# Will this change to a Trainium2 kernel pass its check?

The kernel runs 4 model parts in a row (aimv2, gmlpb, mamba370, rnnt) on the 8 cores of one Trainium2 chip. It is written with Tile and Bass and kept as a source tree under src/, which a build step joins into one file. The check builds it, runs it in the instruction-level simulator with the race detector on, and compares the outputs with a reference. The source before the change passes.

## The change

~~~diff
--- a/src/rnnt/mlp.py
+++ b/src/rnnt/mlp.py
@@ -17,9 +17,9 @@
         if out is xb:
             norm = layer_norm(env, banks, h[:], xb[:], [env.tile(f"r_ln_{n}") for n in ("c", "sq", "rs")], DK, D)
             next(norm)
-            bg("c", "sum3")
+            bg("y2", "half1 7")
             next(norm)
-            bg("c", "sum6")
+            bg("c", "sum4")
     for _ in norm:
         pass
     for d in range(DK):
@@ -28,6 +28,8 @@
         else:
             nc.vector.tensor_scalar(out=h[:, d, :], in0=h[:, d, :], scalar1=col("g_m", d), scalar2=col("b_m", d), op0=ALU.mult, op1=ALU.add)
     up(env, prm, h, hid, [banks.tile([128, T]) for _ in range(4)])
+    bg("y2", "rows")
+    env.outbox[2].store([lambda t: t[:, :]])
     bg("c", "rows1")
     for d in range(DK):
         ps = banks.tile([128, T])
--- a/src/rnnt/recur.py
+++ b/src/rnnt/recur.py
@@ -31,8 +31,8 @@
         old = state[:]
         if i < 9:
             bg("c", f"down{i + 1}" if i < 8 else "part_sent")
-        if i > 6:
-            bg("y2", ("half1 2", "half1 5", "rows")[i - 7])
+        if i > 7:
+            bg("y2", ("half1 2", "half1 5")[i - 8])
     use(env, LOG_EXP)
     return trail
 
--- a/src/schedule.py
+++ b/src/schedule.py
@@ -66,6 +66,5 @@
                 pass
             bg.add("y2", mamba.rest())
             rnnt.recur()
-            env.outbox[2].store([lambda t: t[:, :]])
             rnnt.finish()
 
~~~

## Review

The change moves background steps of the y2 stream from src/rnnt/recur.py into src/rnnt/mlp.py, drops the c call for sum3 there, puts sum4 in the place of sum6 and moves the store of env.outbox[2] there. What does src/schedule.py set up around rnnt.recur and rnnt.finish?

~~~text
$ cat -n src/schedule.py | sed -n '1,75p'
1	from itertools import chain, zip_longest
2	from concourse import mybir
3	from src.aimv2 import plan as aimv2_plan
4	from src.aimv2.emit import boxes
5	from src.aimv2.stages import Aimv2
6	from src.common import consts, vectors
7	from src.common.background import Background, warm
8	from src.common.env import Env
9	from src.common.exchange import Exchange
10	from src.common.pipeline import Pipeline
11	from src.common.sends import Outbox
12	from src.common.stream import Stream
13	from src.gmlpb import plan as gmlpb_plan
14	from src.gmlpb.stages import Gmlpb
15	from src.mamba370 import plan as mamba_plan
16	from src.mamba370.stages import Mamba
17	from src.rnnt import plan as rnnt_plan
18	from src.rnnt.stages import Rnnt
19	E = mybir.EngineType
20	STAGES = "start a_norm a_qkv a_att a_oproj a_mlp a_mlp2 a_mlp3 a_down g_in g_spat g_out m_in m_mix m_out r_in r_rec r_mlp end".split()
21	REMOTE = "got_ab got_c h2_ab part_got0 part_got1 g_side_all g_got h2_c_all m_h_all m_x_rows m_got sums_c".split()
22	def run(tc, ins, outs):
23	    bufs = consts.BUFS | aimv2_plan.bufs() | gmlpb_plan.bufs() | mamba_plan.bufs() | rnnt_plan.bufs()
24	    with Env(tc, ins, outs, STAGES, bufs) as env:
25	        env.stream, env.background, env.pipeline = Stream(env), Background(), Pipeline(env)
26	        env.y0_boxes, env.outbox = boxes(env), {i: Outbox(env, f"y{i}", outs[i][:, :]) for i in (1, 2, 3)}
27	        bg = env.background
28	        env.exchange = Exchange(env, REMOTE, [o.box for o in (*env.y0_boxes.values(), *env.outbox.values())], 20)
29	        with env.exchange.open(), tc.manual_schedule(engines={E.PE, E.Activation, E.DVE, E.SP, E.Pool}):
30	            vectors.clear_rows(env, ("aimv2", "gmlpb", "mamba", "rnnt", "long_row", "short_row", "tiny_row"))
31	            env.consts = consts.Consts(env)
32	            aimv2, gmlpb, mamba, rnnt = Aimv2(env), Gmlpb(env), Mamba(env), Rnnt(env)
33	            aimv2.attend(gmlpb.prm.load_early, lambda: [layer.prm.load_small() for layer in (gmlpb, mamba, rnnt)])
34	            gmlpb.prm.gains((5, 6, 7))
35	            aimv2.cross()
36	            stores = list(gmlpb.prm.turn_pos(range(4), (4, 5, 6, 7)))
37	            for keep in stores + list(gmlpb.prm.turn_pos((4, 5), (4, 5))):
38	                keep()
39	            gmlpb.prm.vec.turn(6)
40	            for half in (1, 0):
41	                gmlpb.prm.load_in(half)
42	            aimv2.tp.load_up()
43	            bg.add("rest", aimv2.rest())
44	            early = mamba.prm.prepare(3)
45	            aimv2.feed_forward({0: lambda: next(early), 10: lambda: next(early)})
46	            gmlpb.prm.load_out()
47	            gmlpb.norm()
48	            gmlpb.project()
49	            mamba.prm.load()
50	            gmlpb.spatial(lambda: mamba.prm.fold("conv", slice(0, 512)))
51	            gmlpb.finish(lambda: mamba.prm.fold("gate", slice(512, 768)))
52	            mamba.enter(gmlpb.rows)
53	            aimv2.tp.load_down()
54	            rnnt.prm.fetch("w_in")
55	            bg("c", "silu1")
56	            mamba.scan()
57	            rnnt.prm.fetch("w_back")
58	            bg("c", "silu2")
59	            gmlpb.emit()
60	            aimv2.first_rows()
61	            bg.finish("rest")
62	            mamba.finish()
63	            rnnt.prm.fetch("w_o")
64	            stores = chain(*(box.thirds() for box in (env.y0_boxes["ab", 0], env.y0_boxes["ab", 1], env.outbox[1])))
65	            for _ in zip_longest(rnnt.prm.fetch_slowly("w_mup", "w_mdown"), stores):
66	                pass
67	            bg.add("y2", mamba.rest())
68	            rnnt.recur()
69	            env.outbox[2].store([lambda t: t[:, :]])
70	            rnnt.finish()
~~~

The change edits two marker calls and inserts a y2 marker call and a store in src/rnnt/mlp.py. What do the lines around them allocate, read and write?

~~~text
$ cat -n src/rnnt/mlp.py | sed -n '1,70p'
1	from src.common.arena import BF16
2	from src.common.env import ACT, ALU
3	from src.common.norms import layer_norm
4	from src.common.tokens import seq_parts
5	from src.rnnt.config import D, DK, HT, T
6	def mlp(env, prm, trail):
7	    nc, col, banks, bg = env.nc, prm.vec.col, env.banks([0, 1, 2, 3]), env.background
8	    x, xb, h, hid, y3T = (env.tile(n) for n in ("r_x", "r_xb", "r_h", "r_hid", "y3T"))
9	    flat = trail[:].rearrange("p k i j -> p k (i j)")
10	    ps = banks.tile([128, DK, T])
11	    for d in range(DK):
12	        for k in range(DK):
13	            nc.tensor.matmul(ps[:, d, :], prm.w_o[:, k, 128 * d : 128 * d + 128], flat[:, k, :], start=k == 0, stop=k == DK - 1)
14	    for out in (xb, x):
15	        for d in range(DK):
16	            nc.vector.scalar_tensor_tensor(out=out[:, d, :], in0=ps[:, d, :], scalar=col("b_o", d), in1=env.y2T[:, d, :T], op0=ALU.add, op1=ALU.add)
17	        if out is xb:
18	            norm = layer_norm(env, banks, h[:], xb[:], [env.tile(f"r_ln_{n}") for n in ("c", "sq", "rs")], DK, D)
19	            next(norm)
20	            bg("c", "sum3")
21	            next(norm)
22	            bg("c", "sum6")
23	    for _ in norm:
24	        pass
25	    for d in range(DK):
26	        if d % 2:
27	            nc.scalar.activation(out=h[:, d, :], in_=h[:, d, :], func=ACT.Identity, scale=col("g_m", d), bias=col("b_m", d))
28	        else:
29	            nc.vector.tensor_scalar(out=h[:, d, :], in0=h[:, d, :], scalar1=col("g_m", d), scalar2=col("b_m", d), op0=ALU.mult, op1=ALU.add)
30	    up(env, prm, h, hid, [banks.tile([128, T]) for _ in range(4)])
31	    bg("c", "rows1")
32	    for d in range(DK):
33	        ps = banks.tile([128, T])
34	        for k in range(HT):
35	            nc.tensor.matmul(ps[:], prm.w_mdown[:, k, 128 * d : 128 * d + 128], hid[:, k, :], start=k == 0, stop=k == HT - 1)
36	        nc.vector.scalar_tensor_tensor(out=y3T[:, d, :], in0=ps[:], scalar=col("b_mdown", d), in1=x[:, d, :], op0=ALU.add, op1=ALU.add)
37	    return y3T
38	def up(env, prm, h, hid, tiles):
39	    nc, col = env.nc, prm.vec.col
40	    def product(m):
41	        def run(ps):
42	            for k in range(DK):
43	                ins = nc.tensor.matmul(ps[:], prm.w_mup[:, k, 128 * m : 128 * m + 128], h[:, k, :], start=k == 0, stop=k == DK - 1)
44	            return ins
45	        return run
46	    def copy(m):
47	        if m % 2:
48	            return lambda eng, ps: eng.activation(out=hid[:, m, :], in_=ps[:], func=ACT.Relu, bias=col("b_mup", m))
49	        return lambda eng, ps: eng.tensor_scalar(out=hid[:, m, :], in0=ps[:], scalar1=col("b_mup", m), scalar2=0.0, op0=ALU.add, op1=ALU.max)
50	    env.pipeline.run("mup", tiles, [(("dve", "act")[m % 2], product(m), copy(m)) for m in range(HT)], [h, hid, prm.w_mup, prm.vec.cols])
51	def emit(env, y3T, aside):
52	    nc, ps, y = env.nc, env.bank(0, [T, DK, 128], BF16), env.tile("y3")
53	    for d in range(DK):
54	        nc.tensor.transpose(out=ps[:, d, :], in_=y3T[:, d, :], identity=env.consts.ident[:])
55	    nc.vector.tensor_copy(out=y[:], in_=ps[:].rearrange("p k d -> p (k d)"))
56	    parts = seq_parts(y)
57	    env.outbox[3].send(parts, own=False)
58	    env.outbox[3].store([], parts)
59	    aside()
60	    env.outbox[3].store([lambda t: t[:, :].rearrange("(i s) d -> i s d", s=48)[:, 6:, :]])
~~~

Hazards to check: banks used by y2 inside layer_norm, the y2T the mlp reads at line 16, the outbox store order, and the marker sequence. How does Background advance a stream to a marker?

~~~text
$ cat -n src/common/background.py | sed -n '1,60p'
1	class Background:
2	    def __init__(self):
3	        self.chains, self.passed = {}, {}
4	    def add(self, name, gen):
5	        self.chains.setdefault(name, []).append(gen)
6	        self.passed.setdefault(name, [])
7	    def step(self, name):
8	        chain = self.chains.get(name, [])
9	        while chain:
10	            try:
11	                self.passed[name].append(next(chain[0]))
12	                return self.passed[name][-1]
13	            except StopIteration:
14	                chain.pop(0)
15	    def __call__(self, name, last):
16	        assert last not in self.passed[name], f"{name}: {last} is behind {self.passed[name][-1]}"
17	        while (at := self.step(name)) != last:
18	            assert at is not None, f"{name} has no step {last}: {self.passed[name]}"
19	    def finish(self, name):
20	        while self.step(name) is not None:
21	            pass
22	def warm(env, n, bank=7):
23	    ps = env.bank(bank, [128, 512])
24	    for i in range(n):
25	        env.nc.tensor.matmul(ps[:], env.consts.ident[:], env.consts.tri[:], start=i == 0, stop=i == n - 1)
~~~

src/schedule.py line 67 adds mamba.rest as the y2 stream. What does mamba.rest yield?

~~~text
$ cat -n src/mamba370/stages.py | sed -n '1,80p'
1	from src.mamba370.conv import conv
2	from src.mamba370.decay import Decay
3	from src.mamba370.mix import Mix
4	from src.mamba370.norm_in import norm_in
5	from src.mamba370.out import OutProj, emit
6	from src.mamba370.params import Params
7	from src.mamba370.project import Project
8	from src.mamba370.spread import own_columns, spread
9	class Mamba:
10	    def __init__(self, env):
11	        self.env, self.prm = env, Params(env)
12	    def enter(self, rows):
13	        env, self.h_all = self.env, self.env.exchange.tiles["m_h_all"]
14	        h, sent = norm_in(env)
15	        env.exchange.broadcast(self.h_all[:], h[:], repeat="R p k n -> S p R k n")
16	        env.stream.hold(sent)
17	        rows()
18	        for part in range(2):
19	            self.prm.load_out(part)
20	        self.rows = spread(env, env.y1)
21	    def scan(self):
22	        env, prm = self.env, self.prm
23	        p = Project(env, prm, self.h_all)
24	        p.step_sizes()
25	        for c in (2, 3):
26	            p.channels(c)
27	        d = Decay(env, prm, p.dt)
28	        for c in (0, 1):
29	            p.channels(c)
30	        d.by_row()
31	        for c in (2, 3, 0, 1):
32	            conv(env, prm, p.u, c)
33	        d.later()
34	        m = Mix(env, prm, p, d)
35	        p.banks = env.banks([0, 1])
36	        for c in (4, 5):
37	            p.channels(c)
38	        m.pairs()
39	        m.exponents(0)
40	        m.values()
41	        m.exponents(1)
42	        m.heads()
43	        self.got = env.exchange.tiles["m_got"]
44	        env.exchange.broadcast(self.got[:], m.send[:], rearrange="R p S c n -> S p R c n")
45	        env.stream.hold(m.sent)
46	        self.x = own_columns(env, self.rows, 6)
47	    def finish(self):
48	        self.out = OutProj(self.env, self.prm, self.got, self.x)
49	        for _ in self.out.half(0):
50	            pass
51	        self.env.y2T = self.out.y2T
52	    def rest(self):
53	        yield from self.out.half(1)
54	        emit(self.env, self.env.y2T)
55	        yield "rows"
~~~

Background steps in program order to the named marker, and mamba.rest passes on the steps of OutProj.half(1), then runs emit and yields rows. What are the markers, banks, and tiles of OutProj.half and emit?

~~~text
$ cat -n src/mamba370/out.py | sed -n '1,80p'
1	from src.common.arena import BF16
2	from src.common.env import ALU
3	from src.common.norms import rms_scale
4	from src.common.tables import LOG_EXP, use
5	from src.common.tokens import A, seq_parts
6	from src.mamba370.config import DK, INNER, OUT
7	KT = INNER // 128
8	class OutProj:
9	    def __init__(self, env, prm, got, x):
10	        self.env, self.prm, self.x, self.y2T = env, prm, x, env.tile("y2T")
11	        sq, self.rs = env.tile("m_sq"), env.tile("m_rs_o")
12	        flat, self.scaled = got[:].rearrange("p r c n -> p (r c) n"), env.tile("m_scaled")
13	        use(env, LOG_EXP)
14	        gains = prm.vec.cols[:, prm.vec.base["g_o"] : prm.vec.base["g_o"] + KT]
15	        env.nc.vector.tensor_tensor(out=self.scaled[:], in0=flat, in1=gains.unsqueeze(2).to_broadcast([128, KT, A]), op=ALU.mult)
16	        rms_scale(env, env.bank(0, [128, A])[:], sq[:], self.rs[:], flat, KT, INNER)
17	    def half(self, j):
18	        nc, ps, y = self.env.nc, self.env.bank(1 if j == 0 else 7, [128, DK, A]), self.env.tile("m_y")
19	        for d in range(DK):
20	            at = 128 * (DK * j + d)
21	            for k in range(KT):
22	                nc.tensor.matmul(ps[:, d, :], self.prm.w_o[k][:, at : at + 128], self.scaled[:, k, :], start=k == 0, stop=k == KT - 1)
23	                if k % 8 == 7:
24	                    yield f"half{j} {2 * d + k // 8}"
25	        ins = nc.vector.tensor_tensor(out=y[:], in0=ps[:], in1=self.rs[:].unsqueeze(1).to_broadcast([128, DK, A]), op=ALU.mult)
26	        if j == 0:
27	            self.env.stream.hold(ins)
28	        nc.vector.tensor_tensor(out=self.y2T[:, DK * j : DK * j + DK, :], in0=y[:], in1=self.x[:], op=ALU.add)
29	def emit(env, y2T):
30	    nc, ps, y = env.nc, env.bank(7, [A, OUT // 128, 128], BF16), env.tile("y2")
31	    for d in range(OUT // 128):
32	        nc.tensor.transpose(out=ps[:, d, :], in_=y2T[:, d, :], identity=env.consts.ident[:])
33	    nc.scalar.copy(out=y[:], in_=ps[:].rearrange("p k d -> p (k d)"))
34	    env.outbox[2].send(seq_parts(y))
~~~

The mlp reads or writes r_x, r_h, r_hid and the r_ln tiles while y2 half 1 may still be live after the change. Which stages does the memory plan state for each rnnt tile?

~~~text
$ grep -rnE . src/rnnt/plan.py
1:from src.common import vectors
2:from src.common.arena import BF16, F32, Buf
3:from src.rnnt.config import D, DK, HID, HT, SEQS, STEPS, T
4:def bufs():
5:    b = vectors.bufs("rnnt", 32, "a_norm", "r_in", "end")
6:    for key, k, n, born, dies in (("w_in", DK, 1536, "m_in", "r_in"), ("w_back", DK, 1536, "m_mix", "r_rec"), ("w_o", DK, D, "m_out", "end"), ("w_mup", DK, HID, "m_out", "end"), ("w_mdown", HT, D, "m_out", "end")):
7:        b[f"r_{key}"] = Buf([128, k, n], BF16, born, dies)
8:    for key in ("state", "r", "z", "n", "d"):
9:        b[f"r_{key}"] = Buf([128, DK, SEQS], F32, "r_rec", "r_rec", 2)
10:    for gate in "rz":
11:        b[f"r_drive_{gate}"] = Buf([128, 2, STEPS, DK, SEQS], BF16, "r_in", "r_rec")
12:    return b | {
13:        "r_h0": Buf([SEQS, D], BF16, "a_norm", "r_in"),
14:        "r_h0T": Buf([128, DK, SEQS], BF16, "r_in", "r_rec"),
15:        "r_trail": Buf([128, DK, STEPS, SEQS], BF16, "r_rec", "end"),
16:        "r_x": Buf([128, DK, T], F32, "r_mlp", "end"),
17:        "r_xb": Buf([128, DK, T], BF16, "r_mlp", "r_mlp"),
18:        "r_h": Buf([128, DK, T], BF16, "r_mlp", "r_mlp"),
19:        "r_hid": Buf([128, HT, T], BF16, "r_mlp", "end"),
20:        "r_ln_c": Buf([128, DK, T], BF16, "r_mlp", "r_mlp"),
21:        "r_ln_sq": Buf([128, DK, T], BF16, "r_mlp", "r_mlp"),
22:        "r_ln_rs": Buf([128, T], F32, "r_mlp", "r_mlp"),
23:        "y3T": Buf([128, DK, T], BF16, "r_mlp", "end"),
24:        "y3": Buf([T, D], BF16, "r_mlp", "end"),
25:    }
~~~

OutProj and emit use mamba tiles whose life now runs into the r_mlp code. Until which stage does each mamba tile live?

~~~text
$ grep -rnE . src/mamba370/plan.py
1:from src.common import vectors
2:from src.common.arena import BF16, F32, Buf
3:from src.mamba370.config import DK, MYH, OUT, PACK, T, TAPS, TILES, VAL, W_O, WIDTH
4:def bufs():
5:    sp = {f"m_sp{i}": Buf([128, TILES, MYH], F32, "m_in", "m_in") for i in range(2)}
6:    return sp | vectors.bufs("mamba", 40, "a_norm", "a_oproj", "r_rec") | {
7:        "m_raw": Buf([128, 2, DK, WIDTH], BF16, "g_in", "g_out"),
8:        "m_raw_dt": Buf([128, 2, DK, MYH], BF16, "a_norm", "m_in"),
9:        "m_low_dt": Buf([128, DK, MYH], F32, "a_oproj", "a_mlp2", 2),
10:        "m_low": Buf([128, 512], F32, "g_spat", "g_out", 2),
11:        "m_w_conv": Buf([128, DK, 512], BF16, "g_spat", "m_in"),
12:        "m_w_gate": Buf([128, DK, 256], BF16, "g_spat", "m_in"),
13:        "m_w_dt": Buf([128, DK, MYH], BF16, "a_oproj", "m_in"),
14:        "m_diag": Buf([128, 4, TAPS, 128], BF16, "a_oproj", "m_in"),
15:        "m_heads": Buf([128, 3, MYH], F32, "a_oproj", "m_mix"),
16:        "tiny_row": Buf([128, 3 * MYH], BF16, "start", "m_in"),
17:        "m_skip": Buf([128, 2, 128], BF16, "a_oproj", "m_mix"),
18:        "m_w_o0": Buf([128, W_O[0], OUT], BF16, "m_in", "r_rec"),
19:        "m_w_o1": Buf([128, W_O[1], OUT], BF16, "m_in", "r_rec"),
20:        "m_h_sq": Buf([128, DK, 64], BF16, "m_in", "m_in"),
21:        "m_rs": Buf([128, 64], F32, "m_in", "m_in"),
22:        "m_h": Buf([128, DK, 64], BF16, "m_in", "m_in"),
23:        "m_h_all": Buf([128, 8, DK, 64], BF16, "start", "m_in"),
24:        "m_x_rows": Buf([64, 512], BF16, "start", "m_out"),
25:        "m_u": Buf([128, 4, 3 + T], BF16, "m_in", "m_mix"),
26:        "m_gate": Buf([128, 2, T], BF16, "m_in", "m_mix"),
27:        "m_dt": Buf([128, TILES, MYH], F32, "m_in", "m_mix"),
28:        "m_da": Buf([128, TILES, MYH], BF16, "m_in", "m_mix"),
29:        "m_run_r": Buf([128, TILES, MYH], F32, "m_in", "m_mix"),
30:        "m_cb": Buf([128, PACK], BF16, "m_in", "m_mix"),
31:        "m_vdt": Buf([128, TILES, VAL], BF16, "m_in", "m_mix"),
32:        "m_after": Buf([128, MYH, TILES, 128], BF16, "m_in", "m_mix"),
33:        "m_fade": Buf([128, PACK], BF16, "m_mix", "m_mix", 3),
34:        "m_send": Buf([128, 8, 2, 64], BF16, "m_mix", "m_out"),
35:        "m_got": Buf([128, 8, 2, 64], BF16, "start", "r_rec"),
36:        "m_scaled": Buf([128, 16, 64], BF16, "m_out", "r_rec"),
37:        "m_sq": Buf([128, 16, 64], BF16, "m_out", "m_out"),
38:        "m_rs_o": Buf([128, 64], F32, "m_out", "r_rec"),
39:        "m_x": Buf([128, DK, 64], BF16, "m_mix", "r_rec"),
40:        "m_y": Buf([128, 4, 64], F32, "m_out", "r_rec", 2),
(43 lines in all)
~~~

The plan lets m_w_o0, m_w_o1, m_scaled, m_rs_o, m_x and m_y die at r_rec, while r_x, r_h, r_hid, y3T and the r_ln tiles are born at r_mlp, yet half1 6, half1 7 and the rows step now run in mlp. May the arena place these on shared bytes?

~~~text
$ cat -n src/common/arena.py | sed -n '1,80p'
1	from dataclasses import dataclass
2	from math import prod
3	from concourse import mybir
4	BF16, F32 = mybir.dt.bfloat16, mybir.dt.float32
5	LIMIT, BANK = 208 * 1024, 2048
6	@dataclass
7	class Buf:
8	    shape: list
9	    dtype: object
10	    born: str
11	    dies: str
12	    slots: int = 1
13	    @property
14	    def bytes(self):
15	        size = prod(self.shape[1:]) * (2 if self.dtype == BF16 else 4)
16	        return (size + 31) // 32 * 32 * self.slots
17	def first_fit(bufs, stages, key):
18	    at, done = {}, []
19	    for name, b in sorted(bufs.items(), key=key):
20	        lo, hi = stages.index(b.born), stages.index(b.dies)
21	        assert lo <= hi, name
22	        off = 0
23	        for o, size, l, h in sorted(done):
24	            if l <= hi and lo <= h and o < off + b.bytes and off < o + size:
25	                off = o + size
26	        at[name] = off
27	        done.append((off, b.bytes, lo, hi))
28	    return max(o + s for o, s, _, _ in done), at
29	def place(bufs, stages):
30	    span = lambda b: stages.index(b.dies) - stages.index(b.born) + 1
31	    keys = [lambda kv: (-kv[1].bytes, kv[0]), lambda kv: (-kv[1].bytes * span(kv[1]), kv[0]), lambda kv: (-span(kv[1]), -kv[1].bytes, kv[0])]
32	    keys += [lambda kv: (kv[1].bytes < 4096, -span(kv[1]), -kv[1].bytes, kv[0]), lambda kv: (kv[1].bytes < 8192, stages.index(kv[1].born), -kv[1].bytes, kv[0])]
33	    keys += [lambda kv, e=e: (-kv[1].bytes * span(kv[1]) ** e, kv[0]) for e in (0.25, 0.5, 0.75, 1.5, 2.0)]
34	    keys += [lambda kv, b=b: (kv[1].bytes < b, stages.index(kv[1].born), -kv[1].bytes, kv[0]) for b in (2048, 4096, 11000, 16000)]
35	    keys += [lambda kv, b=b: (kv[1].bytes < b, stages.index(kv[1].dies), -kv[1].bytes, kv[0]) for b in (2048, 4096, 8192, 11000, 16000)]
36	    top, at = min((first_fit(bufs, stages, k) for k in keys), key=lambda r: r[0])
37	    assert top <= LIMIT, f"SBUF plan needs {top} of {LIMIT} bytes"
38	    return at
39	class Arena:
40	    def __init__(self, env, stages, bufs):
41	        self.bufs, self.at, self.count = bufs, place(bufs, stages), {}
42	        self.sbuf, self.psum = env.pool("arena"), env.psum_pool("banks")
43	    def tile(self, name, shape=None):
44	        b, n = self.bufs[name], self.count.get(name, 0)
45	        self.count[name] = n + 1
46	        off = self.at[name] + b.bytes // b.slots * (n % b.slots)
47	        return self.sbuf.tile(list(shape or b.shape), b.dtype, offset=off, name=f"{name}_{n}")
48	    def bank(self, i, shape, dtype=F32):
49	        n = self.count[i] = self.count.get(i, 0) + 1
50	        return self.psum.tile(list(shape), dtype, offset=BANK * i, name=f"bank{i}_{n}")
51	class Banks:
52	    def __init__(self, arena, banks):
53	        self.arena, self.banks, self.n = arena, list(banks), 0
54	    def tile(self, shape, dtype=F32):
55	        self.n += 1
56	        return self.arena.bank(self.banks[(self.n - 1) % len(self.banks)], shape, dtype)
~~~

docs may state what happens when a tile at a fixed offset overlaps an older tile that is still used. Which pages say so?

~~~text
$ grep -rnE 'offset=|overlap|released' docs
(library or docs, not printed)
~~~

The grep of docs pointed to docs/trainium-docs/programming-models/02-tile.md lines 48 to 65 for tiles with an offset. What happens when an older overlapped tile is used after the newer one's first write?

~~~text
$ cat -n docs/trainium-docs/programming-models/02-tile.md | sed -n '44,66p'
(library or docs, not printed)
~~~

02-tile.md line 48 showed that, for tiles placed with an offset, the first write of a tile waits for the last use of the tiles written before it on its bytes. Line 62 names a case that ends the compile with a deadlock: a single instruction whose source tile and destination tile are different tiles on common bytes. Which sizes stand in the config file of rnnt?

~~~text
$ grep -rnE . src/rnnt/config.py
1:STEPS, SEQS = 10, 6
2:T = STEPS * SEQS
3:D, DK = 512, 4
4:HID, HT = 2048, 16
~~~

The size of m_w_o0 and m_w_o1 is W_O times OUT in BF16. What does the mamba config state for them?

~~~text
$ grep -rnE . src/mamba370/config.py
1:T, D, DK = 512, 512, 4
2:HEADS, MYH, E, N = 32, 4, 64, 128
3:VAL, INNER, OUT = 256, 2048, 1024
4:COLS = {"val": (0, 256), "pg": (256, 256), "gate": (512, 256), "dt": (768, 4)}
5:WIDTH = 768
6:TILES = T // 128
7:TAPS = 4
8:W_O = (8, 8)
9:PACK = 1280
10:REST = {0: (512, 384), 1: (896, 256), 2: (1152, 128)}
~~~

The config lines gave W_O (8, 8) with OUT 1024, so m_w_o0 and m_w_o1 take 16384 bytes per partition each, and r_hid takes 1920. The offsets themselves were not computed, so the overlap stays open and is weighed as likely. Does the changed kernel stop on a cycle of waits?

## Verdict

1. The change moves half1 6, half1 7, the tail of OutProj.half(1) and emit from recur into mlp. The outbox[2] store follows them.
2. Marker order holds on y2: half1 2, 5, 7, then rows. The assertion in background.py line 16 does not fail for y2.
3. Banks: y2 uses bank 7 (out.py 18 and 30), mlp banks 0 to 3. No bank is shared between these.
4. y2T: mlp line 16 reads columns 0 to 3, and half 1 writes columns 4 to 7.
5. The outbox send still precedes its store. The waits between them were not followed further and stay open with low weight.
6. Memory: mamba370/plan.py lets m_w_o0, m_w_o1, m_scaled, m_rs_o, m_x and m_y die at r_rec. rnnt/plan.py bears r_x, r_xb, r_h, r_hid and r_ln_c at r_mlp, so first_fit in arena.py may put them on the same bytes. Before, all y2 work preceded mlp. Now r_xb is written before half1 6 and 7 read the weights, and r_hid before the tail reads m_x and m_rs_o.
7. By 02-tile.md line 48, the first write of a tile placed with an offset waits until each tile that was written before it on the same bytes has been used for the last time. For m_w_o0 and m_w_o1 that use now comes after line 16 in the program. If r_xb shares bytes with the weights that half1 6 and 7 read, the wait is a cycle, since manual_schedule (src/schedule.py line 29) keeps PE's products in program order and the layer norm's, which read r_xb, come first. The offsets were not computed; an overlap is likely, so this weighs most: deadlock.

Forecast: deadlock.

## The check

~~~text
tile_stack_aimv2_gmlpb_mamba370_rnnt.py: 51 modules, 1813 lines
E   concourse.bass_interp.DeadlockException: Deadlock detected!
E   Tile r_xb_0_5287 (needed by I-5308, InstTensorScalarPtr from src/rnnt/mlp.py:16) is waiting for a slot of tag 'offset=5824 bytes=480 bufs=1 align_bytes=32' of pool 'arena' (bufs=1); live tiles on the bytes of that tag's free slots: m_w_o0_0_2778.
E   If tiles on the same bytes must be live at the same time, give one of them other bytes, for example with offset= or a larger ring window.
Core 0 deadlocked waiting for tile slot r_xb_0_5287 (space=SB, bytes=61440, tag=Some("offset=5824 bytes=480 bufs=1 align_bytes=32_arena_95")) in I-5308
(cores stuck: [0]; every core's waits and its program are in check.log)
1 failed
~~~

## Finding the cause

The build stopped on a tile slot cycle, as forecast: r_xb lies at offset 5824, on bytes of m_w_o0. What does the check report once the tiles that the late part of y2 still reads or writes are kept through r_mlp?

The message names r_xb at offset 5824, first written at src/rnnt/mlp.py line 16, waiting for m_w_o0 on the same bytes. src/mamba370/plan.py lets m_w_o0 die at r_rec and src/rnnt/plan.py bears r_xb at r_mlp, so place may share the bytes. The change's bg("y2", "half1 7") in mlp.py puts the last products of m_w_o0 after that write in the program, and the layer norm in between reads r_xb. The write waits for the last use of m_w_o0, and manual_schedule (src/schedule.py line 29) keeps those products on PE behind the layer norm's products, which wait for r_xb: a cycle. The other tiles of half 1, m_w_o1, m_scaled, m_rs_o, m_x and m_y, carry the same stage and are used by half1 7 or by the step to rows, so their last use, too, now comes after the stage at which the plan lets them die.

~~~diff
--- a/src/mamba370/plan.py
+++ b/src/mamba370/plan.py
@@ -15,8 +15,8 @@
         "m_heads": Buf([128, 3, MYH], F32, "a_oproj", "m_mix"),
         "tiny_row": Buf([128, 3 * MYH], BF16, "start", "m_in"),
         "m_skip": Buf([128, 2, 128], BF16, "a_oproj", "m_mix"),
-        "m_w_o0": Buf([128, W_O[0], OUT], BF16, "m_in", "r_rec"),
-        "m_w_o1": Buf([128, W_O[1], OUT], BF16, "m_in", "r_rec"),
+        "m_w_o0": Buf([128, W_O[0], OUT], BF16, "m_in", "r_mlp"),
+        "m_w_o1": Buf([128, W_O[1], OUT], BF16, "m_in", "r_mlp"),
         "m_h_sq": Buf([128, DK, 64], BF16, "m_in", "m_in"),
         "m_rs": Buf([128, 64], F32, "m_in", "m_in"),
         "m_h": Buf([128, DK, 64], BF16, "m_in", "m_in"),
@@ -33,11 +33,11 @@
         "m_fade": Buf([128, PACK], BF16, "m_mix", "m_mix", 3),
         "m_send": Buf([128, 8, 2, 64], BF16, "m_mix", "m_out"),
         "m_got": Buf([128, 8, 2, 64], BF16, "start", "r_rec"),
-        "m_scaled": Buf([128, 16, 64], BF16, "m_out", "r_rec"),
+        "m_scaled": Buf([128, 16, 64], BF16, "m_out", "r_mlp"),
         "m_sq": Buf([128, 16, 64], BF16, "m_out", "m_out"),
-        "m_rs_o": Buf([128, 64], F32, "m_out", "r_rec"),
-        "m_x": Buf([128, DK, 64], BF16, "m_mix", "r_rec"),
-        "m_y": Buf([128, 4, 64], F32, "m_out", "r_rec", 2),
+        "m_rs_o": Buf([128, 64], F32, "m_out", "r_mlp"),
+        "m_x": Buf([128, DK, 64], BF16, "m_mix", "r_mlp"),
+        "m_y": Buf([128, 4, 64], F32, "m_out", "r_mlp", 2),
         "y2T": Buf([128, OUT // 128, 64], BF16, "m_out", "end"),
         "y2": Buf([64, OUT], BF16, "r_rec", "end"),
     }
~~~

The six tiles should get bytes apart from the tiles born at r_mlp, so the cycle should be gone and the build likely goes through. The plan likely still fits in 208 KiB, and the outputs likely match. The main risk is that the new placement exceeds the limit.

~~~text
tile_stack_aimv2_gmlpb_mamba370_rnnt.py: 51 modules, 1813 lines
Relative error of output 0 in the simulator: 3.546e-03
Relative error of output 1 in the simulator: 5.654e-03
Relative error of output 2 in the simulator: 7.376e-03
Relative error of output 3 in the simulator: 8.683e-03
1 passed
~~~

The fix was run again with one part left out at a time (lines of the changed kernel):
- src/mamba370/plan.py:18: needed; without it: E   concourse.bass_interp.DeadlockException: Deadlock detected!
- src/mamba370/plan.py:36: not needed, the check passes without it.
- src/mamba370/plan.py:38: not needed, the check passes without it.

What is left of the fix, which passes:

~~~diff
--- a/src/mamba370/plan.py
+++ b/src/mamba370/plan.py
@@ -15,8 +15,8 @@
         "m_heads": Buf([128, 3, MYH], F32, "a_oproj", "m_mix"),
         "tiny_row": Buf([128, 3 * MYH], BF16, "start", "m_in"),
         "m_skip": Buf([128, 2, 128], BF16, "a_oproj", "m_mix"),
-        "m_w_o0": Buf([128, W_O[0], OUT], BF16, "m_in", "r_rec"),
-        "m_w_o1": Buf([128, W_O[1], OUT], BF16, "m_in", "r_rec"),
+        "m_w_o0": Buf([128, W_O[0], OUT], BF16, "m_in", "r_mlp"),
+        "m_w_o1": Buf([128, W_O[1], OUT], BF16, "m_in", "r_mlp"),
         "m_h_sq": Buf([128, DK, 64], BF16, "m_in", "m_in"),
         "m_rs": Buf([128, 64], F32, "m_in", "m_in"),
         "m_h": Buf([128, DK, 64], BF16, "m_in", "m_in"),
~~~

## Why

In src/rnnt/mlp.py the change puts bg("y2", "half1 7") after the write of r_xb at line 16 and the layer norm's first products, which read r_xb. The products of half1 6, which read m_w_o0, follow both. By 02-tile.md line 48, a write of r_xb on bytes of m_w_o0, a tile placed with an offset and written before, waits for the last use of m_w_o0, here later in the program. The build stopped with r_xb waiting for those bytes. With m_w_o0 and m_w_o1 kept until r_mlp the check passed; without the part at plan.py:18 it deadlocked again. The runs do not isolate m_w_o1.

In these runs the last stage r_rec for m_w_o0 held while half 1 ended inside recur and failed once half 1 ran on into mlp, where r_mlp held.

Read before the verdict: src/schedule.py:1-75, src/rnnt/mlp.py:1-70, src/common/background.py:1-60, src/mamba370/stages.py:1-80, src/mamba370/out.py:1-80, src/common/arena.py:1-80, docs/trainium-docs/programming-models/02-tile.md:44-66.
